# Will this change to a Trainium2 kernel pass its check?

The kernel runs 3 model parts in a row (sdxl, openelm, qwen317) on the 8 cores of one Trainium2 chip. It is written with Tile and Bass and kept as a source tree under src/, which a build step joins into one file. The check builds it, runs it in the instruction-level simulator with the race detector on, and compares the outputs with a reference. The source before the change passes.

## The change

~~~diff
--- a/src/common/fold.py
+++ b/src/common/fold.py
@@ -48,11 +48,20 @@
     a = act.did(act.eng.activation(r, r, Act.Exp, scale=-0.5))
     if put:
         put()
-    dve.wait(dve, dve.did(dve.eng.scalar_tensor_tensor(out=halves(xg[:]), in0=pair[:, :, 0:320], scalar=tot[:, 0:1], in1=halves(gain), op0=Alu.subtract, op1=Alu.mult)))
-    beat(s, dve, stage)
+    def centre(c):
+        for b in range(2):
+            lo, hi = max(c.start, 320 * b), min(c.stop, 320 * b + 320)
+            if lo < hi:
+                n = dve.did(dve.eng.scalar_tensor_tensor(out=xg[:, lo:hi], in0=pair[:, b, lo - 320 * b:hi - 320 * b], scalar=tot[:, 0:1], in1=gain[:, lo:hi], op0=Alu.subtract, op1=Alu.mult))
+        return n
+    pieces, counts = [slice(128 * a, 128 * b) for a, b in cuts], []
+    centred = centre(pieces[0])
     dve.wait(act, a)
-    pieces = [slice(128 * a, 128 * b) for a, b in cuts]
-    return [dve.did(dve.eng.scalar_tensor_tensor(out=xn[:, c], in0=xg[:, c], scalar=r, in1=bias[:, c], op0=Alu.mult, op1=Alu.add)) for c in pieces]
+    for c, after in zip(pieces, pieces[1:] + [None]):
+        dve.wait(dve, centred)
+        counts.append(dve.did(dve.eng.scalar_tensor_tensor(out=xn[:, c], in0=xg[:, c], scalar=r, in1=bias[:, c], op0=Alu.mult, op1=Alu.add)))
+        centred = centre(after) if after else None
+    return counts
 def turn(s, xn, ready, cuts, outs, banks):
     pe, done = s.pe, []
     for (a, b), bank, n, lane, out in zip(cuts, banks, ready, (s.act, s.dve, s.act), outs):
--- a/src/common/outputs.py
+++ b/src/common/outputs.py
@@ -5,10 +5,9 @@
 def others(k, i, own):
     half = lambda ap, c: ap.rearrange("(h n) (c f) -> c n h f", h=2, c=2)[c, own:]
     return [(half(k.outs[i], c), half(k.received[i], c)) for c in range(2)]
-def store(k, rows, last=False):
-    queues = (k.sp, k.act) if last else (k.sp,)
-    for rank, _ in arms(k, mybir.EngineType.SP, *[mybir.EngineType.Activation] * last):
+def store(k, rows):
+    for rank, _ in arms(k, mybir.EngineType.SP):
         if not rank:
-            for i, (out, src) in enumerate(rows):
-                queues[i % len(queues)].dma_start(out=out, in_=src)
+            for out, src in rows:
+                k.sp.dma_start(out=out, in_=src)
 
--- a/src/openelm/ffn.py
+++ b/src/openelm/ffn.py
@@ -35,13 +35,14 @@
     t = k.t
     with section(k, "openelm_ffn") as s:
         s.act.eng.preload_act_table(Act.Silu)
-        warm(s, 4, "e_ffn")
+        warm(s, 7, "e_ffn")
         s.dve.did(s.dve.eng.memset(t["e_hid"][64:128, len(ROWS) - 1, :], 0.0))
         banks = Banks(s, "e_ffn")
         ready = up(s, banks)
         partial_sums(s, banks, lambda a, m: t["e_hid"][:, a, 128 * m:128 * m + 128], lambda a: t["e_wdn"][:, a, :], range(len(ROWS)), ready,
                      pieces(t), (s.act, s.dve, s.act))
         rows_of_qwen.start(s)
+        warm(s, 3, "e_ffn")
         s.finished(s.pe, "ident", "identf", "resid", "e_hRa", "e_hRb", "e_wg", "e_wu", "e_wdn", "e_hid")
         s.finished(s.act, "e_sil", *k.pair)
         s.finished(s.dve, "e_sil", "e_hid", *k.pair)
--- a/src/qwen317/ffn.py
+++ b/src/qwen317/ffn.py
@@ -117,5 +117,5 @@
         s.finished(pe, k.pair[2], t["pickQ"], t["resid"], t["ident"], t["sumQ"], t["q_rsR"])
 def store_out(k):
     out = k.outs[2].rearrange("(r t) (q f) -> (t q) r f", r=8, q=4)
-    store(k, [(out[32 * i:32 * i + 32], k.t["y2R"][32 * i:32 * i + 32]) for i in range(2)], last=True)
+    store(k, [(out, k.t["y2R"][:])])
 
--- a/src/sdxl/cross.py
+++ b/src/sdxl/cross.py
@@ -109,11 +109,10 @@
         n = project(s, pair, mix, w, range(BLOCKS, 2 * BLOCKS), banks=(b,))[0]
         s.ready(lane, lane.take(pe, n, t[f"coS{b}"][:], pair[:, b, 0:320]), t[f"coS{b}"])
     send(0, act)
+    send(1, dve)
     g.turn(1, normed)
     put[1] = g.put(1, dve)
-    own = [g.mix(0, put[0], act)]
-    send(1, dve)
-    own.append(g.mix(1, put[1], act))
+    own = [g.mix(0, put[0], act), g.mix(1, put[1], act)]
     for each, part in zip(own, (range(0, 3), range(3, 5))):
         pe.wait(*each)
         project(s, t.pair_of("cross", "next"), mix, w, part, first=False, last=False)
--- a/src/sdxl/ln1.py
+++ b/src/sdxl/ln1.py
@@ -9,10 +9,20 @@
         n = dve.did(dve.eng.bn_stats(out=bn[:, i, :], in_=x[:, 320 * i:320 * i + 320]))
     dve.wait(dve, n)
     return dve.did(dve.eng.bn_aggr(out=st[:, 0:2], in_=bn))
-def rstd(s, st, n):
+def sums(s, x, junk, st):
+    act = s.act
+    act.did(act.eng.activation(junk[0], x, Act.Copy, accum_out=st[:, 0:1]))
+    return act.did(act.eng.activation(junk[1], x, Act.Square, accum_out=st[:, 1:2]))
+def moments(s, n, sums, st):
+    dve = s.dve
+    dve.wait(s.act, n)
+    dve.wait(dve, dve.did(dve.eng.tensor_scalar(out=sums, in0=sums, scalar1=1.0 / 1280, scalar2=None, op0=Alu.mult)))
+    dve.did(dve.eng.tensor_copy(st[:, 0:1], sums[:, 0:1]))
+    return dve.did(dve.eng.scalar_tensor_tensor(out=st[:, 1:2], in0=sums[:, 0:1], scalar=sums[:, 0:1], in1=sums[:, 1:2], op0=Alu.mult, op1=Alu.subtract))
+def rstd(s, st, n, sign):
     act, r = s.act, st[:, 2:3]
     act.wait(s.dve, n)
-    act.wait(act, act.did(act.eng.activation(r, st[:, 1:2], Act.Ln, bias=s.k.eps[EPS])))
+    act.wait(act, act.did(act.eng.activation(r, st[:, 1:2], Act.Ln, scale=sign, bias=s.k.eps[EPS])))
     return act.did(act.eng.activation(r, r, Act.Exp, scale=-0.5))
 def turn(s, normed):
     k, t, pe, act, dve = s.k, s.k.t, s.pe, s.act, s.dve
@@ -40,8 +50,10 @@
     s.act.eng.preload_act_table_set("natural_log_exp_and_others")
     copy = turn_vectors(s, 0, t.bank("ln1", "vectors"))
     warm(s, 11, "ln1", cut=2)
-    found = [rstd(s, st[:, 4 * j:4 * j + 4], stats(s, t[f"x{j}"], st[:, 4 * j:4 * j + 4], st[:, 8 + 24 * j:32 + 24 * j].rearrange("p (a b) -> p a b", b=6)))
-             for j in range(2)]
+    junk = [t["hT"][:, a:a + 5, :].rearrange("p k n -> p (k n)") for a in (0, 5)]
+    summed = sums(s, t["x1"][:, :], junk, st[:, 32:34])
+    found = [rstd(s, st[:, 0:4], stats(s, t["x0"], st[:, 0:4], st[:, 8:32].rearrange("p (a b) -> p a b", b=6)), 1.0)]
+    found.append(rstd(s, st[:, 4:8], moments(s, summed, st[:, 32:34], st[:, 4:8]), -1.0))
     normed = []
     for j in range(2):
         dve.wait(s.act, found[j])
~~~

## Review

The change touches six files, with these subjects: the fold normalisation, the output store queues, warm-up counts, the send order in cross, and the sums for ln1. What does ln1.py look like before the change, and which tiles does it write and wait for?

~~~text
$ cat -n src/sdxl/ln1.py | sed -n '1,80p'
1	from src.common.arena import BF16
2	from src.common.consts import turn_vectors, vec
3	from src.common.kernel import Act, Alu
4	from src.common.warm import warm
5	from src.sdxl.config import EPS
6	def stats(s, x, st, bn):
7	    dve = s.dve
8	    for i in range(4):
9	        n = dve.did(dve.eng.bn_stats(out=bn[:, i, :], in_=x[:, 320 * i:320 * i + 320]))
10	    dve.wait(dve, n)
11	    return dve.did(dve.eng.bn_aggr(out=st[:, 0:2], in_=bn))
12	def rstd(s, st, n):
13	    act, r = s.act, st[:, 2:3]
14	    act.wait(s.dve, n)
15	    act.wait(act, act.did(act.eng.activation(r, st[:, 1:2], Act.Ln, bias=s.k.eps[EPS])))
16	    return act.did(act.eng.activation(r, r, Act.Exp, scale=-0.5))
17	def turn(s, normed):
18	    k, t, pe, act, dve = s.k, s.k.t, s.pe, s.act, s.dve
19	    banks = t.banks("ln1", "turned")
20	    views = [b.bitcast(BF16).rearrange("p (k n) -> p k n", k=4) for b in banks]
21	    turned, ready = {}, {}
22	    for j in range(2):
23	        pe.wait(dve, normed[j])
24	        for kk in range(10):
25	            inst = pe.eng.transpose(views[kk // 4][:, kk % 4, 128 * j:128 * j + 128], t[f"xn{j}"][:, 256 * (kk // 2) + kk % 2:256 * (kk // 2) + 256:2], t["ident"][:, :])
26	            if kk % 4 == 3 or kk == 9:
27	                turned[kk // 4] = pe.did(inst)
28	    for kk in range(10):
29	        out, src = t["hT"][:, kk, :], views[kk // 4][:, kk % 4, :]
30	        g, b = (vec(k, name, 5 * (kk % 2) + kk // 2) for name in ("sdxl_g_a", "sdxl_b_a"))
31	        if kk < 4:
32	            act.wait(pe, turned[kk // 4])
33	            ready[kk] = act, act.did(act.eng.activation(out, src, Act.Identity, bias=b, scale=g))
34	        else:
35	            dve.wait(pe, turned[kk // 4])
36	            ready[kk] = dve, dve.did(dve.eng.tensor_scalar(out=out, in0=src, scalar1=g, scalar2=b, op0=Alu.mult, op1=Alu.add))
37	    return {kk: ready[kk] for kk in (4, 0, 5, 6, 1, 7, 2, 8, 3, 9)}
38	def run(s):
39	    t, st, dve = s.k.t, s.k.t["st1"], s.dve
40	    s.act.eng.preload_act_table_set("natural_log_exp_and_others")
41	    copy = turn_vectors(s, 0, t.bank("ln1", "vectors"))
42	    warm(s, 11, "ln1", cut=2)
43	    found = [rstd(s, st[:, 4 * j:4 * j + 4], stats(s, t[f"x{j}"], st[:, 4 * j:4 * j + 4], st[:, 8 + 24 * j:32 + 24 * j].rearrange("p (a b) -> p a b", b=6)))
44	             for j in range(2)]
45	    normed = []
46	    for j in range(2):
47	        dve.wait(s.act, found[j])
48	        normed.append(dve.did(dve.eng.tensor_scalar(out=t[f"xn{j}"][:, :], in0=t[f"x{j}"][:, :], scalar1=st[:, 4 * j:4 * j + 1],
49	                                                    scalar2=st[:, 4 * j + 2:4 * j + 3], op0=Alu.subtract, op1=Alu.mult)))
50	    copied = copy()
51	    dve.wait(dve, copied)
52	    s.act.wait(dve, copied)
53	    return turn(s, normed)
~~~

Lines 38-53 of ln1.py show the moments of both x0 and x1 taken on the dve lane into st1, and hT written no earlier than turn. Where are hT, st1, x1, xn1 and the ln1 banks placed?

~~~text
$ grep -rnE '"hT"|"st1"|"x1"|"x0"|xn\{|x\{j\}|xn1|"ln1"' src
src/sdxl/plan.py:3:    "ln1": [("turned", (0, 1, 2), ()), ("vectors", (7,), ()), ("spare", (6,), ())],
src/sdxl/plan.py:36:    *((f"x{j}", 156672 + 2560 * j, [128, 1280], BF16, "setup", "s_self") for j in range(2)),
src/sdxl/plan.py:37:    *((f"xn{j}", 161792 + 2560 * j, [128, 1280], BF16, "s_self", "s_self") for j in range(2)),
src/sdxl/plan.py:38:    ("st1", 132608, [128, 64], F32, "s_self", "s_self"),
src/sdxl/plan.py:40:    ("hT", 177152, [128, 10, 256], BF16, "s_self", "s_self"),
src/sdxl/loads.py:6:    out = {"x": [(t[f"x{j}"], t[f"x{j}"][:, :], ins["sdxl_x"][128 * j:128 * j + 128, :]) for j in range(2)]}
src/sdxl/qkv.py:13:        hT = lambda kk: t["hT"][:, kk, :]
src/sdxl/qkv.py:24:            project("v", j, 128, 64 * HEADS, lambda kk: t["hT"][:, kk, 128 * j:128 * j + 128], lambda kk: t["s_wv"][:, kk, :],
src/sdxl/qkv.py:48:        s.finished(s.pe, "s_wq", "s_wk", "s_wv", "hT", "xn0", "xn1", "ident", "vstage0", "mem")
src/sdxl/qkv.py:49:        s.finished(act, "hT", "st1", "vecs0", "epsc", "memT")
src/sdxl/qkv.py:50:        s.finished(dve, "hT", "st1", "vecs0", "x0", "x1", "xn0", "xn1")
src/sdxl/ln1.py:19:    banks = t.banks("ln1", "turned")
src/sdxl/ln1.py:25:            inst = pe.eng.transpose(views[kk // 4][:, kk % 4, 128 * j:128 * j + 128], t[f"xn{j}"][:, 256 * (kk // 2) + kk % 2:256 * (kk // 2) + 256:2], t["ident"][:, :])
src/sdxl/ln1.py:29:        out, src = t["hT"][:, kk, :], views[kk // 4][:, kk % 4, :]
src/sdxl/ln1.py:39:    t, st, dve = s.k.t, s.k.t["st1"], s.dve
src/sdxl/ln1.py:41:    copy = turn_vectors(s, 0, t.bank("ln1", "vectors"))
src/sdxl/ln1.py:42:    warm(s, 11, "ln1", cut=2)
src/sdxl/ln1.py:43:    found = [rstd(s, st[:, 4 * j:4 * j + 4], stats(s, t[f"x{j}"], st[:, 4 * j:4 * j + 4], st[:, 8 + 24 * j:32 + 24 * j].rearrange("p (a b) -> p a b", b=6)))
src/sdxl/ln1.py:48:        normed.append(dve.did(dve.eng.tensor_scalar(out=t[f"xn{j}"][:, :], in0=t[f"x{j}"][:, :], scalar1=st[:, 4 * j:4 * j + 1],
~~~

Plan lines 36-40 put x1 at 159232, xn0 at 161792, st1 at 132608 and hT at 177152; qkv.py line 49 does not name x1 for act, which now reads it. Which files make up the source tree?

~~~text
$ wc -l src/*
     1 src/NAME
   206 src/build.py
    43 src/common/arena.py
    13 src/common/banks.py
   117 src/common/consts.py
    73 src/common/exchange.py
    64 src/common/fold.py
    19 src/common/kernel.py
    34 src/common/matmul.py
    63 src/common/order.py
    13 src/common/outputs.py
    11 src/common/peers.py
    32 src/common/quarter.py
    26 src/common/setup.py
    16 src/common/softmax.py
    33 src/common/stream.py
    17 src/common/warm.py
    14 src/main.py
    75 src/openelm/attn.py
     7 src/openelm/config.py
    61 src/openelm/ffn.py
    36 src/openelm/hand_over.py
    14 src/openelm/loads.py
    50 src/openelm/plan.py
    74 src/openelm/qkv.py
    32 src/openelm/rows.py
    30 src/openelm/tables.py
     5 src/qwen317/config.py
   120 src/qwen317/ffn.py
    33 src/qwen317/intake.py
    14 src/qwen317/loads.py
    21 src/qwen317/plan.py
    11 src/qwen317/rows.py
    69 src/schedule.py
   127 src/sdxl/attn.py
    11 src/sdxl/config.py
   152 src/sdxl/cross.py
    38 src/sdxl/cross_kv.py
    78 src/sdxl/ffn.py
    53 src/sdxl/ln1.py
    22 src/sdxl/loads.py
    70 src/sdxl/plan.py
    58 src/sdxl/qkv.py
    62 src/sdxl/rows.py
  2118 total
~~~

Warm-up counts change too, and the ln1 lines do not show which banks warm-up writes. What does warm write, and into which bank?

~~~text
$ cat -n src/common/warm.py | sed -n '1,17p'
1	def warm(s, n, stage, use="spare", cut=1):
2	    ident, width = s.k.t["ident"], 4 // cut
3	    moving = ident[:, :].unsqueeze(1).broadcast_to([128, width, 128])
4	    bank = s.k.t.bank(stage, use)[:, 0:128 * width]
5	    for _ in range(n * cut):
6	        s.pe.eng.matmul(bank, ident[:, :], moving, start=True, stop=True)
7	def beat(s, lane, stage, n=1, use="spare"):
8	    s.pe.wait(lane)
9	    warm(s, n, stage, use)
10	def paced(s, n, stage, use="spare"):
11	    t, act, before = s.k.t, s.act, [0, 0]
12	    for i in range(n):
13	        act.wait(act, before.pop(0))
14	        before.append(act.n + 1)
15	        act.did(act.eng.copy(t["pace"][:, 256 * (i % 2):256 * (i % 2) + 256], t["epsc"][0:1, 0:1].broadcast_to([1, 256])))
16	        beat(s, act, stage, use=use)
17	    s.finished(act, "pace", "epsc")
~~~

Warm calls change in the openelm ffn section, and the bank they use is unread. What does that section do before and after the new warm call on pe?

~~~text
$ cat -n src/openelm/ffn.py | sed -n '1,61p'
1	from src.common.banks import Banks
2	from src.common.exchange import around, pieces_to_owners
3	from src.common.kernel import Act
4	from src.common.matmul import gated, partial_sums
5	from src.common.order import section
6	from src.common.warm import warm
7	from src.openelm.config import KT, ROWS, SENT, TOKENS
8	from src.qwen317 import rows as rows_of_qwen
9	def up(s, banks):
10	    t, last, first = s.k.t, len(ROWS) - 1, SENT[0]
11	    pieces_ = [t[f"e_hR{c}"][:].rearrange("p r (i m t) -> p i m r t", i=n, m=2) for c, n in zip("ab", SENT)]
12	    h = [piece[:, i] for piece, n in zip(pieces_, SENT) for i in range(n)]
13	    inside = [[(0, w, 128 * a)] for a in range(last) for w in ("e_wg", "e_wu")] + [[(0, "e_wg", 384), (64, "e_wu", 384)]]
14	    taken = [banks.take() for _ in inside]
15	    def product(b, steps):
16	        n = 128 // len(inside[b])
17	        for i in steps:
18	            for p, w, col in inside[b]:
19	                inst = s.pe.eng.matmul(taken[b][1][p:p + n, 0:TOKENS], t[w][:, 3 * (i % 4) + i // 4, col:col + n], h[i],
20	                                       start=i == 0, stop=i == KT - 1)
21	        return s.pe.did(inst) if steps[-1] == KT - 1 else None
22	    for b in range(len(inside)):
23	        product(b, range(first))
24	    done, rest = {-2: 0, -1: 0}, range(first, KT)
25	    for a in range(last):
26	        gate, up_ = ((taken[b][0], taken[b][1][:, 0:TOKENS], product(b, rest)) for b in (2 * a, 2 * a + 1))
27	        done[a] = gated(s, banks, gate, up_, t["e_sil"][:, a % 2, :], done[a - 2], t["e_hid"][:, a, :], Act.Silu)
28	    (q, ps), n = taken[-1], product(len(inside) - 1, rest)
29	    done[last] = gated(s, banks, (q, ps[0:64, 0:TOKENS], n), (q, ps[64:128, 0:TOKENS], n), t["e_sil"][64:128, last % 2, :], done[last - 2],
30	                       t["e_hid"][0:64, last, :], Act.Silu)
31	    return {a: (s.dve, done[a]) for a in range(last + 1)}
32	def pieces(t):
33	    return [(0, 0, t["e_rsS0"]), (1, 0, t["e_rsS1a"]), (1, 768, t["e_rsS1b"])]
34	def run(k):
35	    t = k.t
36	    with section(k, "openelm_ffn") as s:
37	        s.act.eng.preload_act_table(Act.Silu)
38	        warm(s, 4, "e_ffn")
39	        s.dve.did(s.dve.eng.memset(t["e_hid"][64:128, len(ROWS) - 1, :], 0.0))
40	        banks = Banks(s, "e_ffn")
41	        ready = up(s, banks)
42	        partial_sums(s, banks, lambda a, m: t["e_hid"][:, a, 128 * m:128 * m + 128], lambda a: t["e_wdn"][:, a, :], range(len(ROWS)), ready,
43	                     pieces(t), (s.act, s.dve, s.act))
44	        rows_of_qwen.start(s)
45	        s.finished(s.pe, "ident", "identf", "resid", "e_hRa", "e_hRb", "e_wg", "e_wu", "e_wdn", "e_hid")
46	        s.finished(s.act, "e_sil", *k.pair)
47	        s.finished(s.dve, "e_sil", "e_hid", *k.pair)
48	def rows(k):
49	    return [(k.t["e_hR" + x][:], k.t["e_hS" + x][:].rearrange("p k n -> p (k n)")) for x in "ab"]
50	def exchange(k, output):
51	    t = k.t
52	    return around(k, pieces_to_owners([(t["e_rsRa"], [(0, t["e_rsS0"])]), (t["e_rsRb"], [(0, t["e_rsS1a"]), (768, t["e_rsS1b"])])]), stream="sums",
53	                  output=output, delay=5)
54	def total(s):
55	    t, pe = s.k.t, s.pe
56	    p = t.bank("q_intake", "sums")[:, 0:384]
57	    pe.eng.matmul(p, t["identf"][:, :], t["resid"][:, 0:384], start=True, stop=False)
58	    for m, name in enumerate(("e_rsRa", "e_rsRb")):
59	        for q in range(4):
60	            inst = pe.eng.matmul(p[32 * q:32 * q + 32, :], t["sumE"][:, m].rearrange("p e t -> p (e t)"), t[name][:, 384 * q:384 * q + 384], start=False, stop=m == 1)
61	    return s.act.take(pe, pe.did(inst), t["y1"][:], p)
~~~

The e_ffn lines show one warm, ahead of the ring; the diff adds another after partial_sums and rows_of_qwen.start, with pair banks released by act and dve at the end. Which banks does openelm plan give to spare, ring and the sums?

~~~text
$ cat -n src/openelm/plan.py | sed -n '1,50p'
1	from src.common.arena import F32, BF16
2	BANKS = {
3	    "e_in": [("picked", (0,), ()), ("small", (1,), ()), ("turned", (2,), ()), ("spare", (3,), ()), ("products", (4, 5), ()), ("sums", (6, 7), ()),
4	             ("kv_turned", (1,), ("small",)), ("q_turned", (2,), ("turned",))],
5	    "e_attn": [("scores", (0, 1, 2), ()), ("spare", (5,), ()), ("turned", (3, 4, 5), ("spare",)), ("values", (6,), ()), ("sums", (7,), ()),
6	               ("mixed", (6, 0, 3), ("values", "scores", "turned")), ("small", (1,), ("scores",)), ("rows_turned", (2,), ("scores",))],
7	    "e_ffn": [("picked", (7,), ()), ("spare", (6,), ()), ("ring", tuple(range(7)), ("spare",))],
8	}
9	REGIONS = [
10	    ("e_wq", 25600, [128, 12, 768], BF16, "s_ag", "e_in"),
11	    ("e_wkv", 44032, [128, 2, 12, 192], BF16, "s_ag", "e_in"),
12	    ("e_wo", 53248, [128, 6, 1536], BF16, "s_ag", "e_attn"),
13	    ("e_wg", 71680, [128, 12, 448], BF16, "s_ag", "e_ffn"),
14	    ("e_wu", 82432, [128, 12, 448], BF16, "s_ag", "e_ffn"),
15	    ("e_wdn", 93184, [128, 4, 1536], BF16, "s_ag", "e_ffn"),
16	    ("e_tab", 207360, [96, 2, 5, 64], F32, "s_ffn", "e_in"),
17	    ("e_mask", 209920, [128, 256], BF16, "s_ffn", "e_attn"),
18	    ("e_cs", 210688, [96, 2, 32], BF16, "s_ag", "s_ffn"),
19	    ("e_g", 210816, [96, 2, 64], BF16, "s_ag", "s_ffn"),
20	    ("e_iq", 211072, [128, 1], F32, "s_ag", "s_ffn"),
21	    ("e_ik", 206080, [128, 256], BF16, "s_ffn", "s_ffn"),
22	    ("kvR", 125952, [128, 8, 3, 32], BF16, "s_oproj", "e_attn"),
23	    ("e_hRa", 127488, [128, 8, 128], BF16, "s_oproj", "e_ffn"),
24	    ("e_hRb", 141312, [128, 8, 256], BF16, "s_oproj", "e_ffn"),
25	    ("e_rsRa", 156672, [128, 1536], BF16, "e_rs", "q_in"),
26	    ("e_rsRb", 159744, [128, 1536], BF16, "e_rs", "q_in"),
27	    ("ste", 132352, [128, 32], F32, "e_in", "q_in"),
28	    ("rows_bf", 177152, [128, 512], BF16, "e_in", "q_in"),
29	    ("squares", 193536, [128, 512], BF16, "e_in", "q_in"),
30	    ("diag", 211392, [128, 128], BF16, "e_in", "q_in"),
31	    ("e_hT", 178176, [128, 12, 32], BF16, "e_in", "e_in"),
32	    ("e_q5", 179200, [96, 5, 64], F32, "e_in", "e_in"),
33	    ("e_qr", 186880, [96, 5, 64], F32, "e_in", "e_in"),
34	    ("e_tmp", 180480, [96, 2, 5, 64], F32, "e_in", "e_in"),
35	    ("e_rot", 183040, [96, 6, 64], BF16, "e_in", "e_in"),
36	    ("e_kvS", 183808, [128, 96], BF16, "e_in", "e_kv"),
37	    ("e_qT", 184064, [64, 3, 128], BF16, "e_in", "e_attn"),
38	    ("e_v", 184832, [128, 3, 2, 64], BF16, "e_attn", "e_attn"),
39	    ("e_P", 185600, [128, 3, 256], BF16, "e_attn", "e_attn"),
40	    ("e_sq", 185600, [96, 5, 64], F32, "e_in", "e_in"),
41	    ("e_PT", 187392, [128, 3, 2, 128], BF16, "e_attn", "e_attn"),
42	    ("e_mT", 188928, [128, 6, 32], BF16, "e_attn", "e_attn"),
43	    ("e_hSa", 189440, [128, 4, 32], BF16, "e_attn", "e_ag"),
44	    ("e_hSb", 189696, [128, 8, 32], BF16, "e_attn", "e_ag"),
45	    ("e_hid", 190208, [128, 4, 256], BF16, "e_ffn", "e_ffn"),
46	    ("e_sil", 192512, [128, 2, 256], BF16, "e_ffn", "e_ffn"),
47	    ("e_rsS0", 194560, [128, 1536], BF16, "e_ffn", "e_rs"),
48	    *((f"e_rsS1{c}", 197632 + 1536 * i, [128, 768], BF16, "e_ffn", "e_rs") for i, c in enumerate("ab")),
49	    ("y1", 200704, [128, 384], BF16, "q_in", "end"),
50	]
~~~

The e_ffn code hands banks from Banks to partial_sums, whose release is unread. How does Banks hand out and wait for a bank?

~~~text
$ cat -n src/common/banks.py | sed -n '1,13p'
1	class Banks:
2	    def __init__(self, s, stage):
3	        order = s.k.t.uses[stage]["ring"]
4	        self.s, self.order, self.i, self.free = s, list(order), 0, {}
5	    def take(self):
6	        q = self.order[self.i % len(self.order)]
7	        self.i += 1
8	        if q in self.free:
9	            self.s.pe.wait(*self.free[q])
10	        return q, self.s.k.pair[q // 2][:, q % 2, :]
11	    def read(self, q, lane, n):
12	        self.free[q] = (lane, n)
13	        return lane, n
~~~

The waits of partial_sums are unread. Which banks does it take, in what order, and which lanes empty them?

~~~text
$ cat -n src/common/matmul.py | sed -n '1,34p'
1	from src.common.kernel import Alu
2	def accumulate(s, ps, lhs, rhs, steps, first=True, last=True, ready=None):
3	    steps = list(steps)
4	    for i in steps:
5	        if ready:
6	            s.pe.wait(*ready[i])
7	        inst = s.pe.eng.matmul(ps, lhs(i), rhs(i), start=first and i == steps[0], stop=last and i == steps[-1])
8	    return s.pe.did(inst) if last else None
9	def gated(s, banks, gate, up, tmp, free, out, func, gate_bias=None, up_bias=None):
10	    act, dve, (gq, gp, g), (uq, up_, u) = s.act, s.dve, gate, up
11	    act.wait(s.pe, g)
12	    act.wait(dve, free)
13	    a = act.did(act.eng.activation(tmp, gp, func, **({} if gate_bias is None else dict(bias=gate_bias))))
14	    dve.wait(s.pe, u)
15	    dve.wait(act, a)
16	    if up_bias is None:
17	        n = dve.did(dve.eng.tensor_tensor(out=out, in0=up_, in1=tmp, op=Alu.mult))
18	    else:
19	        n = dve.did(dve.eng.scalar_tensor_tensor(out=out, in0=up_, scalar=up_bias, in1=tmp, op0=Alu.add, op1=Alu.mult))
20	    if banks:
21	        banks.read(gq, act, a)
22	        banks.read(uq, dve, n)
23	    return n
24	def partial_sums(s, banks, lhs, w, steps, ready, pieces, lanes):
25	    for m, c0, out in pieces:
26	        used = {}
27	        for n, a in enumerate(range(0, out.shape[-1], 512)):
28	            width = min(512, out.shape[-1] - a)
29	            q, ps = banks.take()
30	            c = accumulate(s, ps[:, 0:width], lambda i: lhs(i, m), lambda i: w(i)[:, c0 + a:c0 + a + width], steps, ready=ready)
31	            lane = lanes[n % len(lanes)]
32	            used[lane.name] = banks.read(q, lane, lane.take(s.pe, c, out[:, a:a + width], ps[:, 0:width]))
33	        for lane, c in used.values():
34	            s.ready(lane, c, out)
~~~

The e_ffn section calls rows_of_qwen.start just before the new warm. What does start write on pe, and into which bank?

~~~text
$ cat -n src/qwen317/rows.py | sed -n '1,11p'
1	from src.common.quarter import Picked
2	PIECES = [(0, 0, 0, 0, 384), (0, 384, 1, 0, 128), (1, 0, 1, 128, 256), (1, 256, 2, 0, 256),
3	          (2, 0, 2, 256, 128), (2, 128, 3, 0, 384), (3, 0, 0, 0, 384), (3, 384, 1, 0, 128)]
4	def picked(s):
5	    return Picked(s, s.k.t.bank("e_ffn", "picked"), PIECES)
6	def start(s):
7	    t = s.k.t
8	    picked(s).add(lambda q: t["identf"][:, 32 * q:32 * q + 32], lambda q, f: t["resid"][:, f], first=True)
9	def finish(s):
10	    t, p = s.k.t, picked(s)
11	    return p.ps, p.add(lambda q: t["sumE"][:, 0].rearrange("p e t -> p (e t)"), lambda q, f: t["e_rsRa"][:, 384 * q + f.start:384 * q + f.stop], last=True)
~~~

Start calls Picked.add on bank 7, while e_ffn spare and the last ring bank are both bank 6. Does Picked.add in quarter.py make pe wait on dve or act before it returns?

~~~text
$ cat -n src/common/quarter.py | sed -n '1,32p'
1	from src.common.kernel import Act, Alu
2	from src.common.warm import beat, warm
3	class Picked:
4	    def __init__(self, s, ps, pieces):
5	        self.s, self.ps, self.pieces = s, ps, pieces
6	    def add(self, lhs, rhs, first=False, last=False):
7	        quarters = [piece[0] for piece in self.pieces]
8	        for i, (q, a, rows, f, n) in enumerate(self.pieces):
9	            start, stop = first and q not in quarters[:i], last and q not in quarters[i + 1:]
10	            inst = self.s.pe.eng.matmul(self.ps[32 * q:32 * q + 32, a:a + n], lhs(rows), rhs(rows, slice(f, f + n)), start=start, stop=stop)
11	        return self.s.pe.did(inst) if last else None
12	def rms_turn(s, ps, n, st, small, bank, eps, stage):
13	    k, pe, act, dve = s.k, s.pe, s.act, s.dve
14	    width, t = ps.shape[-1], s.k.t
15	    ss, r, xb = st[:, 0:1], st[:, 1:2], t["rows_bf"][:, 0:width]
16	    act.wait(pe, n)
17	    warm(s, 1, stage)
18	    squares = act.did(act.eng.activation(t["squares"][:, 0:width], ps, Act.Square, accum_out=ss))
19	    pe.wait(act, squares)
20	    act.wait(pe, pe.did(pe.eng.matmul(small[:, 0:1], t["pair4"][:, :], ss, start=True, stop=True)))
21	    dve.wait(act, squares)
22	    dve.did(dve.eng.tensor_copy(xb, ps))
23	    warm(s, 1, stage)
24	    act.wait(act, act.did(act.eng.activation(r, small[:, 0:1], Act.Ln, scale=1.0 / (4 * width), bias=k.eps[eps])))
25	    beat(s, act, stage)
26	    dve.wait(act, act.did(act.eng.activation(r, r, Act.Exp, scale=-0.5)))
27	    pe.wait(dve, dve.did(dve.eng.tensor_scalar(out=t["diag"][:], in0=t["ident"][:, :], scalar1=r, scalar2=None, op0=Alu.mult)))
28	    blocks = width // 128
29	    v = bank[:, 0:width].rearrange("p (j n) -> p j n", j=blocks)
30	    for j in range(blocks):
31	        inst = pe.eng.matmul(v[:, j, :], xb[:, j:width:blocks], t["diag"][:], start=True, stop=True)
32	    return v, pe.did(inst)
~~~

Picked.add has no wait of its own. The number of ring takes depends on ROWS, which has not been shown. How many entries do ROWS, SENT and KT have?

~~~text
$ cat -n src/openelm/config.py | sed -n '1,7p'
1	EPS = 1e-6
2	TOKENS, KT = 256, 12
3	KEY_HEADS, GROUP = 3, 4
4	OWN = 32
5	SCALE = 0.125
6	ROWS = (128, 128, 128, 64)
7	SENT = (4, 8)
~~~

The results give 7 takes in up and 3 + 2 + 2 in partial_sums, so the fourteenth take is bank 6, read by dve. The store change drops the act queue and writes all rows of y2R in one transfer from sp. Does y2R have 64 rows, so that one transfer covers the same rows?

~~~text
$ grep -rnE y2R src
src/qwen317/plan.py:14:    ("y2R", 53248, [64, 8, 512], BF16, "q_ffn", "end"),
src/qwen317/ffn.py:90:        y2 = self.k.t["y2R"]
src/qwen317/ffn.py:95:    with k.tc.collective(replica_groups=ALL, shared_outs=[t["q_hR"][:], t["q_rsR"][:], k.received[1][:, :], t["y2R"][:, 1:8, :]], sems=5) as cc:
src/qwen317/ffn.py:101:        out = [t["y2R"][:, 0, 256 * b:256 * b + 256] for b in range(2)]
src/qwen317/ffn.py:114:            s.ready(lane, lane.take(pe, counts[b], out[b], p[0:64, b, 0:256]), t["y2R"])
src/qwen317/ffn.py:120:    store(k, [(out[32 * i:32 * i + 32], k.t["y2R"][32 * i:32 * i + 32]) for i in range(2)], last=True)
~~~

The plan gives y2R 64 rows, so one transfer covers both halves. The weightiest risk is bank 6 in openelm_ffn. Does the check report a race there?

## Verdict

1. src/openelm/ffn.py gains warm(s, 3, "e_ffn") after rows_of_qwen.start. warm writes the spare bank, bank 6, on pe without a wait (warm.py lines 4-6; openelm plan line 7).
2. The ring is banks 0 to 6. ROWS has 4 entries, so up takes 2*3 + 1 = 7 banks. partial_sums takes 3 + 2 + 2 = 7 more for widths 1536, 768 and 768. The fourteenth take is bank 6, and its second-lane reader is dve (matmul.py lines 27-32).
3. Before the change pe only wrote bank 7 after that in this section, through Picked.add, which has no wait (quarter.py lines 6-11). Now the warm matmuls overwrite bank 6 while nothing orders them after the dve copy into e_rsS1b. This should fire.
4. ln1: hT is placed in s_self and its later writers on act and dve follow the sums; dve waits for act before xn1, so its x1 count (qkv.py line 50) covers the act read.
5. store: y2R has 64 rows, so one transfer covers both halves.

Forecast: data race.

## The check

~~~text
tile_stack_sdxl_openelm_qwen317.py: 42 modules, 1975 lines
E   concourse.bass_interp.WorkerRaceCondition: Worker process crashed during simulation: 1 (exit code 1), 2 (exit code 1), 3 (exit code 1), 4 (exit code 1), 5 (exit code 1), 6 (exit code 1), 7 (exit code 1), 8 (exit code 1)
E   Worker 1 raised bass_rust.PsumBankConflict: PSUM bank conflict (core 0): PE WRITE(pair3) and the earlier DVE READ(pair3) both use PSUM bank 6, partitions 0-31, and nothing orders them: the earlier instruction is DVE instruction #202 and engine PE is only synchronized with DVE instructions through #199. Two engines may not access one 2048-byte PSUM bank within the same 32-partition quadrant at the same time, reads included and whether or not their bytes overlap (here partitions 0-127 on DVE and 0-127 on PE): the bank is one single-ported RAM per partition and the hardware does not arbitrate. On trn2 the NEFF runs to completion and NRT reports TRAINIUM_NC_ERROR_TYPE_PSUM_COLLISION (NRT_EXEC_COMPLETED_WITH_ERR, code 1004), a colliding read can return corrupted data and a colliding Activation or DVE write is mostly dropped; measured for every pairing of a PE write, an Activation read or write and a DVE read or write in one block, clean across quadrants and across banks. Order the two with a semaphore wait, or put them on different banks. (neuron-cc's scheduler fences such pairs, in a
E   Prior Instruction I-6643 : DVE TensorCopy wait:S[lane_pe]>=152 out=[dt.bfloat16@timed_kernel/e_rsS1b_233_set+512:[[768, 128], [1, 256]]] in=[dt.float32@pair3_set:[[1024, 128], [1, 256]]]  update:S[lane_dve]++1 layer=timed_kernel
E   Current Instruction I-6652 :  PE Matmult out=[dt.float32@pair3_set:[[1024, 128], [1, 512]]] in=[dt.bfloat16@timed_kernel/ident_94_set:[[128, 128], [0, 4], [1, 128]], dt.bfloat16@timed_kernel/ident_94_set:[[128, 128], [1, 128]]] start_tensor_calc=True stop_tensor_calc=True tile_size=(128, 128) tile_position=(0, 0)  layer=timed_kernel
E   Prior READ AP: PhysicalAccessPattern(ap=[[1024, 128], [1, 256]], offset=0, dtype=dt.float32, dynamic_ap_info=None, memref='pair3', memsetref='pair3_set', shape_register=None, bass_ap=None)
E   Current WRITE AP: PhysicalAccessPattern(ap=[[1024, 128], [1, 512]], offset=0, dtype=dt.float32, dynamic_ap_info=None, memref='pair3', memsetref='pair3_set', shape_register=None, bass_ap=None)
E   Prior Instruction Traceback:
E     File "test_sim_stack_sdxl_openelm_qwen317.py", line 1161, in test_tile_stack_sdxl_openelm_qwen317
E       _rtest()
E     File "test_sim_stack_sdxl_openelm_qwen317.py", line 867, in test_tile_stack_sdxl_openelm_qwen317
E       _ret = tile_stack_sdxl_openelm_qwen317_kernel(tc, ins, outs)
E     File "src/main.py:14, in tile_stack_sdxl_openelm_qwen317_kernel
E       schedule__run(common_kernel__Kernel(tc, ins, outs, schedule__STEPS))
E     File "src/schedule.py:58, in schedule__run
E       openelm_ffn__run(k)
E     File "src/openelm/ffn.py:42, in openelm_ffn__run
E       common_matmul__partial_sums(s, banks, lambda a, m: t["e_hid"][:, a, 128 * m:128 * m + 128], lambda a: t["e_wdn"][:, a, :], range(len(openelm_config__ROWS)), ready,
E     File "src/common/matmul.py:32, in common_matmul__partial_sums
E       used[lane.name] = banks.read(q, lane, lane.take(s.pe, c, out[:, a:a + width], ps[:, 0:width]))
E     File "src/common/order.py:26, in take
E       return self.copy(out, src, scale)
E     File "src/common/order.py:22, in copy
E       return self.did(self.eng.tensor_copy(out, src))
E   Current Instruction Traceback:
E     File "test_sim_stack_sdxl_openelm_qwen317.py", line 1161, in test_tile_stack_sdxl_openelm_qwen317
E       _rtest()
E     File "test_sim_stack_sdxl_openelm_qwen317.py", line 867, in test_tile_stack_sdxl_openelm_qwen317
E       _ret = tile_stack_sdxl_openelm_qwen317_kernel(tc, ins, outs)
E     File "src/main.py:14, in tile_stack_sdxl_openelm_qwen317_kernel
E       schedule__run(common_kernel__Kernel(tc, ins, outs, schedule__STEPS))
E     File "src/schedule.py:58, in schedule__run
E       openelm_ffn__run(k)
E     File "src/openelm/ffn.py:45, in openelm_ffn__run
E       common_warm__warm(s, 3, "e_ffn")
E     File "src/common/warm.py:6, in common_warm__warm
E       s.pe.eng.matmul(bank, ident[:, :], moving, start=True, stop=True)
E   (The other workers' errors are in this exception's `raised`, and on stderr.)
1 failed
~~~

## Finding the cause

The check reported the race on bank 6: dve #202 reads it for e_rsS1b, and pe writes it in the new warm. Bank 0 is the next ring bank after fourteen takes. What touches the q_intake banks in the following section?

~~~text
$ cat -n src/qwen317/intake.py | sed -n '1,33p'
1	from src.common.order import section
2	from src.common.outputs import on_the_way, others, store
3	from src.common.quarter import rms_turn
4	from src.openelm import ffn, hand_over
5	from src.qwen317 import rows
6	from src.qwen317.config import EPS
7	def run(k):
8	    t = k.t
9	    with section(k, "openelm_to_qwen") as s:
10	        pe, dve = s.pe, s.dve
11	        s.act.eng.preload_act_table_set("natural_log_exp_and_others")
12	        s.early(s.act, t["squares"][:, 0:1], t["ste"][:, 0:1])
13	        s.early(dve, t["rows_bf"][:, 0:1], t["diag"][:, 0:1])
14	        s.seal(s.act)
15	        ps, n = rows.finish(s)
16	        v, m = rms_turn(s, ps, n, t["ste"], t.bank("q_intake", "small"), t.bank("q_intake", "turned"), EPS, "q_intake")
17	        out = t["q_hS"][:].rearrange("p (j q) n -> p j q n", j=4)
18	        dve.wait(pe, m)
19	        n = dve.did(dve.eng.tensor_copy(out, v[:, :, 0:96].rearrange("p j (q n) -> p j q n", q=3)[:, :, :, 0:16]))
20	        s.ready(dve, n, t["q_hS"])
21	        s.ready(s.act, ffn.total(s), t["y1"])
22	        dve.wait(pe)
23	        dve.did(dve.eng.tensor_copy(t["resid"][:, 0:512], ps))
24	        s.finished(pe, *(t[x] for x in ("e_rsRa", "e_rsRb", "identf", "ident", "sumE", "pair4", "resid", "rows_bf", "diag", "ste")), *k.pair)
25	        s.finished(s.act, *(t[x] for x in ("squares", "ste", "epsc")), *k.pair)
26	        s.finished(dve, *(t[x] for x in ("rows_bf", "diag", "ident", "ste", "resid")), *k.pair)
27	def of_y1(y):
28	    return y.rearrange("(h r v) (q f) -> q h v r f", h=2, r=8, q=4)
29	def out(k):
30	    return on_the_way(k, 1, of_y1, k.t["y1"])
31	def store_out(k):
32	    own = [(of_y1(k.outs[1])[q, h, :, 0], k.t["y1"][32 * q + 16 * h:32 * q + 16 * h + 16]) for q in range(4) for h in range(2)]
33	    store(k, hand_over.rows_out(k) + own + others(k, 1, 16))
~~~

e_ffn total, called at intake line 21, has pe matmuls write the q_intake bank named sums, which act copies after them; the number of that bank is not printed. The patch moves the late warm to bank 0, behind Banks.take. Does the changed kernel now pass the whole check?

The message names a PE write and the earlier DVE instruction #202, a TensorCopy of 256 columns into e_rsS1b, both on PSUM bank 6, with PE synchronised only through DVE #199. The copy is the take at matmul.py line 32. The ring is banks 0 to 6; up takes 7 and partial_sums takes 3 + 2 + 2, so the last product lies in bank 6, which is also the spare bank of e_ffn. rows_of_qwen.start writes bank 7 with no wait, and the added line warm(s, 3, "e_ffn") at src/openelm/ffn.py line 45 then writes 512 columns of bank 6 while dve may still read it. The opening warm stands ahead of the ring and is harmless; the added late one set off the race.

~~~diff
--- a/src/openelm/ffn.py
+++ b/src/openelm/ffn.py
@@ -42,7 +42,8 @@
         partial_sums(s, banks, lambda a, m: t["e_hid"][:, a, 128 * m:128 * m + 128], lambda a: t["e_wdn"][:, a, :], range(len(ROWS)), ready,
                      pieces(t), (s.act, s.dve, s.act))
         rows_of_qwen.start(s)
-        warm(s, 3, "e_ffn")
+        banks.take()
+        warm(s, 3, "e_ffn", use="ring")
         s.finished(s.pe, "ident", "identf", "resid", "e_hRa", "e_hRb", "e_wg", "e_wu", "e_wdn", "e_hid")
         s.finished(s.act, "e_sil", *k.pair)
         s.finished(s.dve, "e_sil", "e_hid", *k.pair)
~~~

The fifteenth take is bank 0 and makes pe wait for the act copy out of it, the first part of e_rsS0, after which the three matmuls write bank 0 alone. The conflict on bank 6 should go away and the kernel likely passes, the values of the ln1 sums being one part not yet seen.

~~~text
tile_stack_sdxl_openelm_qwen317.py: 42 modules, 1976 lines
Relative error of output 0 in the simulator: 4.924e-03
Relative error of output 1 in the simulator: 6.198e-03
Relative error of output 2 in the simulator: 7.278e-03
1 passed
~~~

## Why

In src/openelm/ffn.py the added late warm(s, 3, "e_ffn") makes pe write PSUM bank 6. The fourteenth ring take, the last product of partial_sums, is bank 6 too, and dve copies 256 columns of it into e_rsS1b. Neither rows_of_qwen.start nor warm waits for that copy. The first run raised PsumBankConflict: DVE instruction #202, PE synchronized only through #199. With banks.take() and warm on ring bank 0 the check passed. That patch changed the bank and added a pe wait for an act copy at once, so the runs do not separate the two.

In the e_ffn stage, warm matmuls on bank 6 ahead of the ring's first product held before the change and in the version that passed; those after its last product, with no wait for the dve copy, failed.

Read before the verdict: src/sdxl/ln1.py:1-80, src/common/warm.py:1-17, src/openelm/ffn.py:1-61, src/openelm/plan.py:1-50, src/common/banks.py:1-13, src/common/matmul.py:1-34, src/qwen317/rows.py:1-11, src/common/quarter.py:1-32, src/openelm/config.py:1-7.
